# Will this change to a Trainium2 kernel pass its check?

The kernel runs 3 model parts in a row (fnetl, yuan, dsdec) on the 8 cores of one Trainium2 chip. It is written with Tile and Bass and kept as a source tree under src/, which a build step joins into one file. The check builds it, runs it in the instruction-level simulator with the race detector on, and compares the outputs with a reference. The source before the change passes.

## The change

~~~diff
--- a/src/dsdec/stage_enter.py
+++ b/src/dsdec/stage_enter.py
@@ -3,6 +3,7 @@
     nc, a, pe, act, dve = kit.nc, kit.arena, kit.pe, kit.act, kit.dve
     with kit.section("dsdec_enter") as s:
         half = KD // 2
+        kit.warm(s, 4, 3)
         for part in range(2):
             total = a.bank(part, 192)
             for r in range(8):
--- a/src/schedule.py
+++ b/src/schedule.py
@@ -54,10 +54,10 @@
 def dsdec(kit):
     nc, a, send = kit.nc, kit.arena, kit.exchange.send
     stage_cache.prepare_weights(kit)
+    stage_cache.turn_sequence(kit, 1)
     stage_enter.run(kit)
     stage_queries.run(kit)
     send(scatter(a["QS"][:], a["GQ"][:]))
-    stage_cache.turn_sequence(kit, 1)
     stage_cache.turn_sequence(kit, 2)
     stage_attend.run(kit)
     send(scatter(a["CS"][:], a["GC"][:]))
--- a/src/yuan/attend.py
+++ b/src/yuan/attend.py
@@ -103,16 +103,22 @@
     p.values_leave(1, full[1], dve, nc.vector)
     p.values_leave(2, full[2], dve, nc.vector)
     act.hold(nc.tensor, heads[0].raised[1])
-    turned = heads[0].turned_leave(heads[0].turn(), act, nc.scalar)
+    kit.warm(s, 5, 1)
+    full = heads[0].turn()
+    turned = heads[0].turned_leave(full, act, nc.scalar)
     heads[1].normalise()
+    kit.warm(s, 0, 0.6)
     act.hold(nc.tensor, turned)
     for line, count in p.values_out:
         line.hold(nc.tensor, count)
     mixed = heads[0].mix()
-    turned = heads[1].turned_leave(heads[1].turn(), dve, nc.vector)
+    full = heads[1].turn()
+    turned = heads[1].turned_leave(full, dve, nc.vector)
+    kit.warm(s, 0, 0.6)
     pe.hold(nc.scalar, mixed)
     act.tick(nc.scalar.copy(a["MIX"][:, 0, :], a.bank(MIXED[0], T)))
     dve.hold(nc.tensor, turned)
     pe.hold(nc.scalar, heads[1].mix())
+    kit.warm(s, 0, 0.4)
     return act.tick(nc.scalar.copy(a["MIX"][:, 1, :], a.bank(MIXED[1], T)))
 
--- a/src/yuan/stage_attention.py
+++ b/src/yuan/stage_attention.py
@@ -5,7 +5,7 @@
 def run(kit):
     nc, a, pe, act, dve = kit.nc, kit.arena, kit.pe, kit.act, kit.dve
     with kit.section("yuan_attention") as s:
-        kit.warm(s, 7, 5)
+        kit.warm(s, 7, 8)
         mixed = attend.run(kit, s)
         kit.stream.feed(until="WDN", after=(pe, 2))
         act.hold(nc.tensor, mixed)
--- a/src/yuan/stage_ffn.py
+++ b/src/yuan/stage_ffn.py
@@ -10,7 +10,7 @@
         parts = [a[f"IN{part}"][:].rearrange("p r (k t) -> p r k t", k=KD // 2) for part in range(2)]
         made = []
         pool.tick(zero_tail(nc.gpsimd, a["HID"]))
-        kit.warm(s, 7, 5)
+        kit.warm(s, 7, 7)
         def products(m, part):
             first, count = FT[m]
             for k in range(KD // 2):
~~~

## Review

The change adds or lengthens calls of kit.warm in dsdec_enter, yuan attention and yuan_ffn, and moves stage_cache.turn_sequence(kit, 1) earlier. Where is warm defined, and which calls of warm and turn_sequence exist across src/?

~~~text
$ grep -rnE 'warm\(|def turn_sequence|turn_sequence\(|def bank' src
src/schedule.py:60:    stage_cache.turn_sequence(kit, 1)
src/schedule.py:61:    stage_cache.turn_sequence(kit, 2)
src/common/kit.py:20:    def warm(self, s, bank, microseconds):
src/common/arena.py:30:    def bank(self, i, cols, *, rows=128, at=0, dtype=mybir.dt.float32):
src/fnetl/stage_ffn.py:82:        kit.warm(s, BIAS_BANK - 1, 5)
src/fnetl/stage_norm.py:15:        kit.warm(s, 3, 5)
src/dsdec/stage_cache.py:50:def turn_sequence(kit, b):
src/dsdec/stage_ffn.py:11:        kit.warm(s, 5, 4)
src/dsdec/stage_finish.py:7:        kit.warm(s, 4, 4)
src/yuan/stage_ffn.py:13:        kit.warm(s, 7, 5)
src/yuan/stage_attention.py:8:        kit.warm(s, 7, 5)
src/yuan/stage_norm.py:13:        kit.warm(s, 4, 5)
~~~

The grep listed warm at src/common/kit.py:20 and its calls, turn_sequence at src/dsdec/stage_cache.py:50, and bank at src/common/arena.py:30. Which bank bytes does warm write, on which engine, and does it wait on or raise any semaphore?

~~~text
$ cat -n src/common/kit.py | sed -n '1,60p'
1	from src.common.arena import Arena
2	from src.common.exchange import Exchange
3	from src.common.lines import Line
4	from src.common.section import Section
5	from src.common.stream import Stream
6	class Kit:
7	    def __init__(self, tc, ins, outs):
8	        self.tc, self.nc, self.ins, self.outs = tc, tc.nc, ins, outs
9	        nc = tc.nc
10	        self.pe = Line(tc, nc.tensor, "pe")
11	        self.act = Line(tc, nc.scalar, "act")
12	        self.dve = Line(tc, nc.vector, "dve")
13	        self.pool = Line(tc, nc.gpsimd, "pool")
14	        self.lines = (self.pe, self.act, self.dve, self.pool)
15	        self.arena = Arena(nc)
16	        self.stream = Stream(tc)
17	        self.exchange = Exchange(tc)
18	    def section(self, name):
19	        return Section(self, name)
20	    def warm(self, s, bank, microseconds):
21	        nc, zero = self.nc, self.arena["ZERO"]
22	        for _ in range(round(microseconds / 0.11)):
23	            ins = nc.tensor.matmul(self.arena.bank(bank, 256), zero[:, :128], zero[:], start=True, stop=True)
24	        self.pe.tick(ins)
25	        s.ends(self.pe, zero)
~~~

Kit.warm issues matmuls into columns 0 to 255 of the given bank with start=True, waits on nothing itself, ticks the pe Line once and calls s.ends(pe, ZERO). In src/yuan/attend.py, a file of the diff, which banks hold which live results?

~~~text
$ cat -n src/yuan/attend.py | sed -n '1,80p'
1	from concourse import mybir
2	from src.common.constants import CAUSAL
3	from src.yuan.config import T, TT
4	from src.yuan.project import Projection, keys, queries
5	ACTF, ALU, AX = mybir.ActivationFunctionType, mybir.AluOpType, mybir.AxisListType
6	SCORES = ((4, 5, 6), (7, 0, 1))
7	TURNED, MIXED = (5, 6), (2, 3)
8	STARTS = (0, 320, 520)
9	class Head:
10	    def __init__(self, kit, head):
11	        self.kit, self.head = kit, head
12	        stat = kit.arena["STAT"][:, 16 + 16 * head : 32 + 16 * head]
13	        self.low, self.total, self.rate = (stat[:, 3 * j : 3 * j + 3] for j in range(3))
14	        self.scored, self.found, self.raised, self.scaled = [], [], [], []
15	    def weights(self, i):
16	        first, rows = TT[i]
17	        return self.kit.arena["P"][:rows, self.head, i, : first + rows]
18	    def score(self):
19	        kit, nc, a = self.kit, self.kit.nc, self.kit.arena
20	        k, q, ident = keys(kit, self.head), queries(kit, self.head), a["CB"]
21	        for i, (first, rows) in enumerate(TT):
22	            s = a.bank(SCORES[self.head][i], first + rows, rows=rows)
23	            nc.tensor.matmul(s, q[:, first : first + rows], k[:, : first + rows], start=True, stop=False)
24	            causal = ident[:rows, CAUSAL : CAUSAL + rows]
25	            ins = nc.tensor.matmul(s[:, first : first + rows], ident[:rows, :rows], causal, start=False, stop=True)
26	            self.scored.append(kit.pe.tick(ins))
27	    def maxima(self):
28	        kit, nc = self.kit, self.kit.nc
29	        for i, (first, rows) in enumerate(TT):
30	            kit.pe.hold(nc.vector, self.scored[i])
31	            s = kit.arena.bank(SCORES[self.head][i], first + rows, rows=rows)
32	            self.found.append(kit.dve.tick(nc.vector.tensor_reduce(self.low[:rows, i : i + 1], s, AX.X, ALU.max, negate=True)))
33	    def exponentials(self):
34	        kit, nc = self.kit, self.kit.nc
35	        for i, (first, rows) in enumerate(TT):
36	            kit.dve.hold(nc.scalar, self.found[i])
37	            s = kit.arena.bank(SCORES[self.head][i], first + rows, rows=rows)
38	            ins = nc.scalar.activation(
39	                self.weights(i), s, ACTF.Exp, bias=self.low[:rows, i : i + 1], accum_out=self.total[:rows, i : i + 1]
40	            )
41	            self.raised.append(kit.act.tick(ins))
42	    def normalise(self):
43	        kit, nc = self.kit, self.kit.nc
44	        for i, (_, rows) in enumerate(TT):
45	            kit.act.hold(nc.vector, self.raised[i])
46	            kit.dve.tick(nc.vector.reciprocal(self.rate[:rows, i : i + 1], self.total[:rows, i : i + 1]))
47	        for i, (_, rows) in enumerate(TT):
48	            kit.dve.hold(nc.vector, kit.dve.n - 2 + i if i == 0 else kit.dve.n)
49	            w = self.weights(i)
50	            self.scaled.append(kit.dve.tick(nc.vector.tensor_scalar_mul(w, w, self.rate[:rows, i : i + 1])))
51	    def turn(self):
52	        kit, nc, a = self.kit, self.kit.nc, self.kit.arena
53	        flat = a.bank(TURNED[self.head], 600, dtype=mybir.dt.bfloat16)
54	        for i, (first, rows) in enumerate(TT):
55	            kit.dve.hold(nc.tensor, self.scaled[i])
56	            for j in range(i + 1):
57	                at, cols = STARTS[j] + first - TT[j][0], TT[j][1]
58	                block = a["P"][:rows, self.head, i, TT[j][0] : TT[j][0] + cols]
59	                ins = nc.tensor.transpose(flat[:cols, at : at + rows], block, a["CB"][:rows, :rows])
60	        return kit.pe.tick(ins)
61	    def turned_leave(self, full, line, engine):
62	        kit, a = self.kit, self.kit.arena
63	        copy = kit.nc.scalar.copy if line is kit.act else kit.nc.vector.tensor_copy
64	        flat = a.bank(TURNED[self.head], 600, dtype=mybir.dt.bfloat16)
65	        kit.pe.hold(engine, full)
66	        for j, (first, rows) in enumerate(TT):
67	            ins = copy(a["PTT"][:rows, self.head, j, : T - first], flat[:rows, STARTS[j] : STARTS[j] + T - first])
68	        return line.tick(ins)
69	    def mix(self):
70	        a, out = self.kit.arena, self.kit.arena.bank(MIXED[self.head], T)
71	        for j, (first, rows) in enumerate(TT):
72	            v = a["V"][:rows, j, 128 * self.head : 128 * self.head + 128]
73	            ins = self.kit.nc.tensor.matmul(out[:, first:], v, a["PTT"][:rows, self.head, j, : T - first], start=j == 0, stop=j == 2)
74	        return self.kit.pe.tick(ins)
75	def run(kit, s):
76	    nc, a, pe, act, dve = kit.nc, kit.arena, kit.pe, kit.act, kit.dve
77	    p, heads = Projection(kit), [Head(kit, 0), Head(kit, 1)]
78	    p.raw(0)
79	    p.raw(1)
80	    p.turn(0)
~~~

Lines 6-7 put head 1 scores in banks 7, 0 and 1 and the turned weights in 5 and 6; exponentials on nc.scalar reads score banks. The printout stopped at line 80. In the remaining body of run in src/yuan/attend.py, which waits of nc.tensor stand before the new bank 5 and bank 0 warms?

~~~text
$ cat -n src/yuan/attend.py | sed -n '75,120p'
75	def run(kit, s):
76	    nc, a, pe, act, dve = kit.nc, kit.arena, kit.pe, kit.act, kit.dve
77	    p, heads = Projection(kit), [Head(kit, 0), Head(kit, 1)]
78	    p.raw(0)
79	    p.raw(1)
80	    p.turn(0)
81	    p.raw(2)
82	    p.turn(1)
83	    p.raw(3)
84	    s.ends(pe, *a.get("GZ", "WK", "WQ"))
85	    p.turn(2)
86	    act.hold(nc.tensor, p.turned[1])
87	    heads[0].score()
88	    heads[0].maxima()
89	    heads[0].exponentials()
90	    p.turn(3)
91	    act.hold(nc.tensor, p.turned[3])
92	    dve.hold(nc.tensor, p.products[3])
93	    heads[1].score()
94	    heads[1].maxima()
95	    kit.pool.hold(nc.tensor, p.by_block)
96	    full = [p.values(0), p.values(1)]
97	    act.hold(nc.tensor, heads[0].raised[0])
98	    full.append(p.values(2))
99	    s.ends(pe, *a.get("GZC", "WV"))
100	    heads[0].normalise()
101	    heads[1].exponentials()
102	    p.values_leave(0, full[0], act, nc.scalar)
103	    p.values_leave(1, full[1], dve, nc.vector)
104	    p.values_leave(2, full[2], dve, nc.vector)
105	    act.hold(nc.tensor, heads[0].raised[1])
106	    turned = heads[0].turned_leave(heads[0].turn(), act, nc.scalar)
107	    heads[1].normalise()
108	    act.hold(nc.tensor, turned)
109	    for line, count in p.values_out:
110	        line.hold(nc.tensor, count)
111	    mixed = heads[0].mix()
112	    turned = heads[1].turned_leave(heads[1].turn(), dve, nc.vector)
113	    pe.hold(nc.scalar, mixed)
114	    act.tick(nc.scalar.copy(a["MIX"][:, 0, :], a.bank(MIXED[0], T)))
115	    dve.hold(nc.tensor, turned)
116	    pe.hold(nc.scalar, heads[1].mix())
117	    return act.tick(nc.scalar.copy(a["MIX"][:, 1, :], a.bank(MIXED[1], T)))
~~~

Of the two heads' raised and scaled counts, nc.tensor holds only head 0's before the first warm(s, 0, 0.6), beside the projection's counts, while head 1's scores in bank 0 are read by heads[1].exponentials on nc.scalar. Hazards: (a) bank 0 overwritten under that read; (b) bank 5 warm; (c) bank 4 and bank 7 warms; (d) turn_sequence(1) moved; (e) pe counts, including after=(pe, 2). How does Line order these?

~~~text
$ grep -rnE '.*' src/common/lines.py
1:class Line:
2:    def __init__(self, tc, engine, name):
3:        self.engine = engine
4:        self.sem = tc.alloc_semaphore(f"line_{name}")
5:        self.n = 0
6:    def tick(self, instruction):
7:        instruction.then_inc(self.sem, 1)
8:        self.n += 1
9:        return self.n
10:    def hold(self, engine, count=None):
11:        engine.wait_ge(self.sem, self.n if count is None else count)
12:    def chain(self):
13:        self.engine.wait_ge(self.sem, self.n)
~~~

Line.hold is a wait_ge on the count given, or on the line's current count if none is given, and a tick adds one, so extra ticks move later counts but not the ones already returned; chain makes the line's own engine wait for its current count. attend.py line 4 imports Projection from src/yuan/project.py. Which banks do raw, turn and values use, and do values share bank 5 or bank 0 with the new warms?

~~~text
$ cat -n src/yuan/project.py | sed -n '1,80p'
1	from concourse import mybir
2	from src.common.constants import TURN_Y
3	from src.yuan.config import KZ, SCALE, T, TT
4	MULT = mybir.AluOpType.mult
5	ORDER = (("WK", 0), ("WQ", 0), ("WK", 1), ("WQ", 1))
6	RAW, TURNED, VALUES = (0, 1), (2, 3), (2, 3, 4)
7	class Projection:
8	    def __init__(self, kit):
9	        self.kit, a = kit, kit.arena
10	        self.z = a["GZ"][:].rearrange("p r (k t) -> p r k t", k=KZ)
11	        self.products, self.turns, self.turned, self.values_out = [], [], [], []
12	        by_block = a["GZC"][:].rearrange("p k (r t) -> p k r t", r=8)
13	        self.by_block = kit.pool.tick(kit.nc.gpsimd.tensor_copy(by_block, self.z.rearrange("p r k t -> p k r t")))
14	    def raw(self, j):
15	        kit, (name, head) = self.kit, ORDER[j]
16	        nc, a, pe, dve = kit.nc, kit.arena, kit.pe, kit.dve
17	        if j >= 2:
18	            dve.hold(nc.tensor, self.products[j - 2])
19	        out = a.bank(RAW[j % 2], T)
20	        for k in range(KZ):
21	            w = a[name][:, k, 128 * head : 128 * head + 128]
22	            ins = nc.tensor.matmul(out, w, self.z[:, :, k, :], start=k == 0, stop=k == KZ - 1)
23	        pe.hold(nc.vector, pe.tick(ins))
24	        if j >= 2:
25	            pe.hold(nc.vector, self.turns[j - 2])
26	        ab = a["AB"][:, j % 2]
27	        nc.vector.tensor_tensor(ab[:, 0, :], out, a["COS2"][:], MULT)
28	        self.products.append(dve.tick(nc.vector.tensor_tensor(ab[:, 1, :], out, a["SIN2"][:], MULT)))
29	    def turn(self, j):
30	        kit = self.kit
31	        nc, a, pe, act, dve = kit.nc, kit.arena, kit.pe, kit.act, kit.dve
32	        if j >= 2:
33	            act.hold(nc.tensor, self.turned[j - 2])
34	        dve.hold(nc.tensor, self.products[j])
35	        out, ab = a.bank(TURNED[j % 2], T), a["AB"][:, j % 2]
36	        nc.tensor.matmul(out, a["CB"][:, :128], ab[:, 0, :], start=True, stop=False)
37	        ins = nc.tensor.matmul(out, a["CB"][:, TURN_Y : TURN_Y + 128], ab[:, 1, :], start=False, stop=True)
38	        self.turns.append(pe.tick(ins))
39	        pe.hold(nc.scalar, self.turns[j])
40	        scale = SCALE if ORDER[j][0] == "WQ" else 1.0
41	        self.turned.append(act.tick(nc.scalar.mul(a["QK"][:, j, :], out, scale)))
42	    def values(self, i):
43	        kit, (first, count) = self.kit, TT[i]
44	        out = kit.arena.bank(VALUES[i], 256, rows=count)
45	        for k in range(KZ):
46	            z = kit.arena["GZC"][:, k, first : first + count]
47	            ins = kit.nc.tensor.matmul(out, z, kit.arena["WV"][:, k, :], start=k == 0, stop=k == KZ - 1)
48	        return kit.pe.tick(ins)
49	    def values_leave(self, i, full, line, engine):
50	        kit, count = self.kit, TT[i][1]
51	        copy = kit.nc.scalar.copy if line is kit.act else kit.nc.vector.tensor_copy
52	        kit.pe.hold(engine, full)
53	        self.values_out.append((line, line.tick(copy(kit.arena["V"][:count, i, :], kit.arena.bank(VALUES[i], 256, rows=count)))))
54	def keys(kit, head):
55	    return kit.arena["QK"][:, ORDER.index(("WK", head)), :]
56	def queries(kit, head):
57	    return kit.arena["QK"][:, ORDER.index(("WQ", head)), :]
~~~

Values lie in banks 2, 3 and 4, so none of the new warms in attend.py meets them; bank 0's raw products are held before head 1's scores at lines 91-93. The unheld reader left is head 1's exponential on nc.scalar. How does the simulator's race detector in lib decide that two accesses race: by ordering through semaphores or by times?

~~~text
$ grep -rnE '[Vv]ector.?clock|happens.before|race_detect|RaceDetect|data race|psum.*race|race.*psum' lib/concourse
(library or docs, not printed)
~~~

The grep named lib/concourse/race_detector.pyi (lines 75, 112, 186) and bass_interp.py but did not show how two accesses are judged. It stays open whether Tile adds a wait of its own. Since every bank comes from Arena.bank at src/common/arena.py:30, are banks raw addresses or tracked tiles?

~~~text
$ cat -n src/common/arena.py | sed -n '1,60p'
1	from concourse import mybir
2	from src.common.plan import PLACES, REGIONS
3	BANK = 512
4	SIZE = {mybir.dt.bfloat16: 2, mybir.dt.float32: 4}
5	class Arena:
6	    def __init__(self, nc):
7	        self.nc, self.placed = nc, {}
8	        total = sum(REGIONS.values())
9	        nc.alloc_sbuf_tensor("arena", [128, total], mybir.dt.uint8, align_bytes=64)
10	        base = nc.sbuf_base - total
11	        self.start = {}
12	        for name, size in REGIONS.items():
13	            self.start[name] = base
14	            base += size
15	        self.touched = set()
16	        self.used = set()
17	        self.banks = [nc.alloc_psum_tensor(f"bank{i}", [128, BANK], mybir.dt.float32) for i in range(8)]
18	    def __getitem__(self, name):
19	        self.used.add(name)
20	        if name not in self.placed:
21	            region, offset, shape, dtype = PLACES[name]
22	            size = SIZE[dtype]
23	            for n in shape[1:]:
24	                size *= n
25	            assert offset + size <= REGIONS[region], (name, offset + size, REGIONS[region])
26	            self.placed[name] = self.nc.alloc_sbuf_tensor_at(name, list(shape), dtype, offset=self.start[region] + offset)
27	        return self.placed[name]
28	    def get(self, *names):
29	        return [self[name] for name in names]
30	    def bank(self, i, cols, *, rows=128, at=0, dtype=mybir.dt.float32):
31	        self.touched.add(i)
32	        whole = self.banks[i][:]
33	        return (whole if dtype == mybir.dt.float32 else whole.bitcast(dtype))[:rows, at : at + cols]
~~~

Arena.bank returns a slice of one raw PSUM tensor per index with no wait of its own, so hazard (a) rests on the holds; ZERO's place is not shown here. The diff also moves turn_sequence(kit, 1) ahead of stage_enter.run and adds bank 4 there. In src/dsdec/stage_cache.py, which engines, banks and waits does turn_sequence use?

~~~text
$ cat -n src/dsdec/stage_cache.py | sed -n '1,80p'
1	from concourse import mybir
2	from src.common.constants import IDENT, TURN_D
3	from src.common.layout import cols
4	from src.common.stream import Load
5	from src.dsdec.config import KC, TILES
6	ALU, BF = mybir.AluOpType, mybir.dt.bfloat16
7	def turn_tiles(kit, banks, jobs):
8	    nc, a, pe = kit.nc, kit.arena, kit.pe
9	    left = []
10	    for n, (dst, tiles, rows) in enumerate(jobs):
11	        if n >= len(banks):
12	            line, count = left[n - len(banks)]
13	            line.hold(nc.tensor, count)
14	        width = 128 * len(tiles)
15	        out = a.bank(banks[n % len(banks)], width, rows=rows, dtype=BF)
16	        for j, tile in enumerate(tiles):
17	            ins = nc.tensor.transpose(out[:, 128 * j : 128 * j + 128], tile, a["CB"][:, :128])
18	        line, engine = (kit.dve, nc.vector) if n % 2 else (kit.act, nc.scalar)
19	        copy = nc.vector.tensor_copy if n % 2 else nc.scalar.copy
20	        pe.hold(engine, pe.tick(ins))
21	        left.append((line, line.tick(copy(dst, out))))
22	def prepare_weights(kit):
23	    nc, a, pe, act, dve = kit.nc, kit.arena, kit.pe, kit.act, kit.dve
24	    with kit.section("dsdec_prepare") as s:
25	        nc.vector.memset(a["M3S"][:], 0.0)
26	        nc.vector.memset(a["QP"][:], 0.0)
27	        dve.tick(nc.vector.memset(a["QS"][:], 0.0))
28	        s.ends(dve, a["QS"])
29	        turn = nc.vector.tensor_scalar_mul(a["M3"][:64, 64:128], a["CB"][:64, TURN_D : TURN_D + 64], a["TURN3"][:64, 1:2])
30	        dve.tick(turn)
31	        dve.chain()
32	        m3, cos = a["M3"][:64, 0:64], a["TURN3"][:64, 0:1]
33	        rotation = nc.vector.scalar_tensor_tensor(m3, a["CB"][:64, IDENT : IDENT + 64], cos, a["M3"][:64, 64:128], ALU.mult, ALU.add)
34	        dve.hold(nc.scalar, dve.tick(rotation))
35	        kit.stream.aside(nc.scalar, [Load("M3S", a["M3S"], a["M3S"][8:72, :], m3)])
36	        s.at(kit.stream.side, kit.stream.side_count, (a["M3"],))
37	        jobs = [(a["WUKT"][:, h, :], [a["WUK"][:, k, 128 * h : 128 * h + 128] for k in range(KC)], 128) for h in range(2)]
38	        turn_tiles(kit, (0, 1, 2, 3), jobs + sequence_jobs(kit, 0))
39	        s.last()
40	        s.ends(pe, *a.get("WUK", "LAT", "ROT", "CB"))
41	        s.ends(act, *a.get("WUKT", "LATT", "ROTT"))
42	        s.ends(dve, *a.get("WUKT", "LATT", "ROTT", "QP", "M3", "M3S", "TURN3"))
43	        s.ends_all(pe, act, dve)
44	def sequence_jobs(kit, b):
45	    a, jobs = kit.arena, []
46	    for k in range(KC):
47	        tiles = [a["LAT"][:, b, t, cols(k)] for t in range(TILES)]
48	        jobs.append((a["LATT"][:, k, b, :], tiles, 128))
49	    return jobs + [(a["ROTT"][:64, b, :], [a["ROT"][:, b, t, :] for t in range(TILES)], 64)]
50	def turn_sequence(kit, b):
51	    a, pe, act, dve = kit.arena, kit.pe, kit.act, kit.dve
52	    with kit.section(f"dsdec_turn{b}") as s:
53	        turn_tiles(kit, (0, 1, 2, 3), sequence_jobs(kit, b))
54	        s.last()
55	        s.ends(pe, *a.get("LAT", "ROT", "CB"))
56	        s.ends(act, *a.get("LATT", "ROTT"))
57	        s.ends(dve, *a.get("LATT", "ROTT"))
58	        s.ends_all(pe, act, dve)
~~~

turn_sequence uses banks 0 to 3, CB, LAT, ROT, LATT and ROTT on nc.tensor, nc.scalar and nc.vector, in its own section, closed by s.last and s.ends_all. prepare_weights already writes LATT and ROTT for sequence 0. kit.py line 4 imports Section from src/common/section. What does a section wait for at its start, and what do ends and last guard?

~~~text
$ cat -n src/common/section.py | sed -n '1,80p'
1	class Section:
2	    def __init__(self, kit, name):
3	        self.kit, self.done = kit, {}
4	        self.guard = kit.tc.tile_critical(name=name, done=self.done)
5	    def __enter__(self):
6	        for line in self.kit.lines:
7	            line.n = 0
8	        self.kit.arena.touched.clear()
9	        self.kit.arena.used.clear()
10	        self.kit.stream.enter(self)
11	        self.guard.__enter__()
12	        return self
13	    def ends(self, line, *tensors):
14	        self.at(line.sem, line.n, tensors)
15	    def ends_all(self, *lines):
16	        for line in lines:
17	            self.ends(line, *(self.kit.arena.banks[i] for i in sorted(self.kit.arena.touched)))
18	    def at(self, sem, value, tensors):
19	        self.done.setdefault((sem, value), []).extend(t[:] for t in tensors)
20	    def last(self):
21	        for line in self.kit.lines:
22	            if line.n:
23	                line.chain()
24	                line.tick(line.engine.nop())
25	                self.at(line.sem, line.n, ())
26	    def __exit__(self, *exc):
27	        listed = {t.name for tensors in self.done.values() for t in tensors}
28	        missing = {name for name in self.kit.arena.used if self.kit.arena.placed[name].name not in listed}
29	        assert exc[0] or not missing, f"done= leaves out {sorted(missing)}: the section would drain"
30	        for line in self.kit.lines:
31	            assert exc[0] or not line.n or (line.sem, line.n) in self.done, "last() is missing"
32	        return self.guard.__exit__(*exc)
~~~

Section resets the line counts, opens tile_critical with the done list, and asserts that used tiles are listed; the waits it shows inside a section are the chains of last(), each before a nop, and none of them stands ahead of the bank 0 warm, so hazard (a) stays. Following the first hunk: in src/dsdec/stage_enter.py, which banks, tiles and ends surround the added bank 4 warm, and is its touched bank listed at the end?

~~~text
$ cat -n src/dsdec/stage_enter.py | sed -n '1,45p'
1	from src.dsdec.config import KD
2	def run(kit):
3	    nc, a, pe, act, dve = kit.nc, kit.arena, kit.pe, kit.act, kit.dve
4	    with kit.section("dsdec_enter") as s:
5	        half = KD // 2
6	        for part in range(2):
7	            total = a.bank(part, 192)
8	            for r in range(8):
9	                ins = nc.tensor.matmul(total, a["CB"][:, :128], a[f"GX{part}"][:, r, :], start=r == 0, stop=r == 7)
10	            line, engine = (act, nc.scalar) if part else (dve, nc.vector)
11	            copy = nc.scalar.copy if part else nc.vector.tensor_copy
12	            pe.hold(engine, pe.tick(ins))
13	            s.ends(pe, a[f"GX{part}"])
14	            x = a["X3T"][:, half * part : half * part + half, :]
15	            line.tick(copy(x, total.rearrange("p (m t) -> p m t", m=half)))
16	            s.ends(line, a["X3T"])
17	        kit.stream.feed(20, after=(pe, pe.n))
18	        s.last()
19	        s.ends(pe, a["CB"])
20	        s.ends_all(pe, act, dve)
~~~

Bank 4 is touched only by the added warm in dsdec_enter among lines 1-20; the parts take banks 0 and 1, ends_all lists touched banks, and feed uses the grown pe.n. For hazard (a): does a page under docs state whether an unordered write and read count as a race even when their times happen not to overlap?

~~~text
$ grep -rnE '[Rr]ace (detector|detection)|[Dd]ata race|\braces?\b' docs
(library or docs, not printed)
~~~

The docs grep pointed to docs/trainium-docs/memories/02-psum.md line 206: unordered accesses by two engines to one PSUM bank and quadrant are reported whatever their bytes, which answers the question of times for (a). Hazard (a) should then fire on the lines read. What the streams and tile places decide for the moved turn_sequence was not opened. Does the check report a race on bank 0?

## Verdict

1. The change adds warms, lengthens two and moves turn_sequence(kit, 1). Kit.warm (kit.py:20-25) writes columns 0-255 of a bank on nc.tensor and waits for nothing.
2. Bank 5 warm: head 0's score 1 lies there (attend.py:6). The hold on heads[0].raised[1] (line 105) stands ahead, and raised[1] follows found[1] (line 36). Values use banks 2, 3, 4 (project.py:6). Closed.
3. First bank 0 warm: SCORES[1][1] is bank 0. heads[1].exponentials reads it on nc.scalar (attend.py:37-41, 101). Ahead of the warm nc.tensor has held head 0's raised[0], raised[1] and scaled (97, 105, 55). Head 0's scaled follows head 0's raised (45) and, in nc.vector order, head 1's maxima (94, 100), not head 1's exponentials. The hold on turned, which follows those exponentials on nc.scalar, comes after the warm. Previously nothing after head 1's scores wrote bank 0 in the function run of src/yuan/attend.py. Write and read are unordered: it fires, as a bank conflict.
4. Later bank 0 warms follow heads[1].turn, which holds heads[1].scaled, hence heads[1].raised. Closed.
5. Counts: Line.tick returns explicit counts (lines.py:6-11); (pe, 2) remains raw(0), after one warm tick. Closed.
6. dsdec_enter: bank 4 is listed by ends_all; banks 0 and 1 carry the work. Open: how Stream and Tile order the moved turn_sequence, and other users of bank 7. Both weigh less than step 3.

Forecast: data race.

## The check

~~~text
tile_stack_fnetl_yuan_dsdec.py: 41 modules, 1753 lines
E   concourse.bass_interp.WorkerRaceCondition: Worker process crashed during simulation: 1 (exit code 1), 2 (exit code 1), 3 (exit code 1), 4 (exit code 1), 5 (exit code 1), 6 (exit code 1), 7 (exit code 1), 8 (exit code 1)
E   Worker 1 raised bass_rust.PsumBankConflict: PSUM bank conflict (core 0): PE WRITE(bank0) and the earlier Activation READ(bank0) both use PSUM bank 0, partitions 0-31, and nothing orders them: the earlier instruction is Activation instruction #83 and engine PE is only synchronized with Activation instructions through #81. Two engines may not access one 2048-byte PSUM bank within the same 32-partition quadrant at the same time, reads included and whether or not their bytes overlap (here partitions 0-119 on Activation and 0-127 on PE): the bank is one single-ported RAM per partition and the hardware does not arbitrate. On trn2 the NEFF runs to completion and NRT reports TRAINIUM_NC_ERROR_TYPE_PSUM_COLLISION (NRT_EXEC_COMPLETED_WITH_ERR, code 1004), a colliding read can return corrupted data and a colliding Activation or DVE write is mostly dropped; measured for every pairing of a PE write, an Activation read or write and a DVE read or write in one block, clean across quadrants and across banks. Order the two with a semaphore wait, or put them on different banks. (neuron-cc's schedul
E   Prior Instruction I-1501 : ACT Activation wait:S[line_pe]>=36 out=[dt.bfloat16@timed_kernel/P_1434_set+1280:[[1920, 120], [1, 240]], dt.float32@timed_kernel/STAT_503_set+36:[[64, 120], [1, 1]]] in=[dt.float32@bank0_set:[[512, 120], [1, 240]], dt.float32@timed_kernel/STAT_503_set+33:[[64, 120], [1, 1]], 1, 0] func=ActivationFunctionType.Exp  update:S[line_act]++1 layer=timed_kernel
E   Current Instruction I-1547 :  PE Matmult out=[dt.float32@bank0_set:[[512, 128], [1, 256]]] in=[dt.bfloat16@timed_kernel/ZERO_175_set:[[256, 128], [1, 256]], dt.bfloat16@timed_kernel/ZERO_175_set:[[256, 128], [1, 128]]] start_tensor_calc=True stop_tensor_calc=True tile_size=(128, 128) tile_position=(0, 0)  layer=timed_kernel
E   Prior READ AP: PhysicalAccessPattern(ap=[[512, 120], [1, 240]], offset=0, dtype=dt.float32, dynamic_ap_info=None, memref='bank0', memsetref='bank0_set', shape_register=None, bass_ap=None)
E   Current WRITE AP: PhysicalAccessPattern(ap=[[512, 128], [1, 256]], offset=0, dtype=dt.float32, dynamic_ap_info=None, memref='bank0', memsetref='bank0_set', shape_register=None, bass_ap=None)
E   Prior Instruction Traceback:
E     File "test_sim_stack_fnetl_yuan_dsdec.py", line 1161, in test_tile_stack_fnetl_yuan_dsdec
E       _rtest()
E     File "test_sim_stack_fnetl_yuan_dsdec.py", line 867, in test_tile_stack_fnetl_yuan_dsdec
E       _ret = tile_stack_fnetl_yuan_dsdec_kernel(tc, ins, outs)
E     File "src/main.py:5, in tile_stack_fnetl_yuan_dsdec_kernel
E       schedule__run(tc, ins, outs)
E     File "src/schedule.py:25, in schedule__run
E       schedule__yuan(kit)
E     File "src/schedule.py:45, in schedule__yuan
E       yuan_stage_attention__run(kit)
E     File "src/yuan/stage_attention.py:9, in yuan_stage_attention__run
E       mixed = yuan_attend__run(kit, s)
E     File "src/yuan/attend.py:101, in yuan_attend__run
E       heads[1].exponentials()
E     File "src/yuan/attend.py:38, in exponentials
E       ins = nc.scalar.activation(
E   Current Instruction Traceback:
E     File "test_sim_stack_fnetl_yuan_dsdec.py", line 1161, in test_tile_stack_fnetl_yuan_dsdec
E       _rtest()
E     File "test_sim_stack_fnetl_yuan_dsdec.py", line 867, in test_tile_stack_fnetl_yuan_dsdec
E       _ret = tile_stack_fnetl_yuan_dsdec_kernel(tc, ins, outs)
E     File "src/main.py:5, in tile_stack_fnetl_yuan_dsdec_kernel
E       schedule__run(tc, ins, outs)
E     File "src/schedule.py:25, in schedule__run
E       schedule__yuan(kit)
E     File "src/schedule.py:45, in schedule__yuan
E       yuan_stage_attention__run(kit)
E     File "src/yuan/stage_attention.py:9, in yuan_stage_attention__run
E       mixed = yuan_attend__run(kit, s)
E     File "src/yuan/attend.py:110, in yuan_attend__run
E       kit.warm(s, 0, 0.6)
E     File "src/common/kit.py:23, in warm
E       ins = nc.tensor.matmul(self.arena.bank(bank, 256), zero[:, :128], zero[:], start=True, stop=True)
E   (The other workers' errors are in this exception's `raised`, and on stderr.)
1 failed
~~~

## Finding the cause

The check answered yes: nothing orders PE's write to bank 0, from kit.warm at line 110 of src/yuan/attend.py, after the Activation read at line 101, #83 being the prior read and #81 the reach. Bank 6, head 0's third score bank, is a candidate. In lines 93-123 of the changed attend.py, which holds precede line 110, and what touches bank 6 next?

~~~text
$ cat -n src/yuan/attend.py | sed -n '87,125p'
87	    heads[0].score()
88	    heads[0].maxima()
89	    heads[0].exponentials()
90	    p.turn(3)
91	    act.hold(nc.tensor, p.turned[3])
92	    dve.hold(nc.tensor, p.products[3])
93	    heads[1].score()
94	    heads[1].maxima()
95	    kit.pool.hold(nc.tensor, p.by_block)
96	    full = [p.values(0), p.values(1)]
97	    act.hold(nc.tensor, heads[0].raised[0])
98	    full.append(p.values(2))
99	    s.ends(pe, *a.get("GZC", "WV"))
100	    heads[0].normalise()
101	    heads[1].exponentials()
102	    p.values_leave(0, full[0], act, nc.scalar)
103	    p.values_leave(1, full[1], dve, nc.vector)
104	    p.values_leave(2, full[2], dve, nc.vector)
105	    act.hold(nc.tensor, heads[0].raised[1])
106	    kit.warm(s, 5, 1)
107	    full = heads[0].turn()
108	    turned = heads[0].turned_leave(full, act, nc.scalar)
109	    heads[1].normalise()
110	    kit.warm(s, 0, 0.6)
111	    act.hold(nc.tensor, turned)
112	    for line, count in p.values_out:
113	        line.hold(nc.tensor, count)
114	    mixed = heads[0].mix()
115	    full = heads[1].turn()
116	    turned = heads[1].turned_leave(full, dve, nc.vector)
117	    kit.warm(s, 0, 0.6)
118	    pe.hold(nc.scalar, mixed)
119	    act.tick(nc.scalar.copy(a["MIX"][:, 0, :], a.bank(MIXED[0], T)))
120	    dve.hold(nc.tensor, turned)
121	    pe.hold(nc.scalar, heads[1].mix())
122	    kit.warm(s, 0, 0.4)
123	    return act.tick(nc.scalar.copy(a["MIX"][:, 1, :], a.bank(MIXED[1], T)))
~~~

The lines showed that the hold at 105 and the waits inside heads[0].turn precede line 110, and that heads[1].turn at 115 is the next use of bank 6 in that stretch. This patch moves that one warm to bank 6, whose head 0 scores those waits cover. Does the race on bank 0 go, and does anything behind it then surface?

The message names a PE write to bank 0 and the earlier Activation read of bank 0, ordered only through Activation instruction #81, while the read is #83. The write is kit.warm(s, 0, 0.6) at line 110 of src/yuan/attend.py; the read is head 1's second exponential, from line 101. Kit.warm waits for nothing. The holds ahead cover head 0's raised[1] (line 105) and head 0's scaled counts inside turn, which follow head 0's raised counts; none covers head 1's raised[1]. The hold on turned, which would cover it in nc.scalar order, is at line 111, after the warm. Bank 6 holds head 0's third scores, whose exponential is covered by scaled[2] in heads[0].turn, so a warm there is ordered.

~~~diff
--- a/src/yuan/attend.py
+++ b/src/yuan/attend.py
@@ -107,7 +107,7 @@
     full = heads[0].turn()
     turned = heads[0].turned_leave(full, act, nc.scalar)
     heads[1].normalise()
-    kit.warm(s, 0, 0.6)
+    kit.warm(s, 6, 0.6)
     act.hold(nc.tensor, turned)
     for line, count in p.values_out:
         line.hold(nc.tensor, count)
~~~

The bank 0 conflict should be gone, and the check likely passes: bank 6 is read by head 0's third exponential before scaled[2], and heads[1].turn writes it later on the same engine. Left unread are the stream and the tile places that the moved turn_sequence meets.

~~~text
tile_stack_fnetl_yuan_dsdec.py: 41 modules, 1753 lines
Relative error of output 0 in the simulator: 2.731e-03
Relative error of output 1 in the simulator: 6.265e-03
Relative error of output 2 in the simulator: 7.225e-03
1 passed
~~~

## Why

The change failed in src/yuan/attend.py at the first kit.warm(s, 0, 0.6), line 110. Bank 0 holds head 1's second scores, which heads[1].exponentials (line 101) reads on nc.scalar; kit.warm writes the bank on nc.tensor and waits for nothing. Of the two heads' raised and scaled counts, the nc.tensor holds before it cover only head 0's, and the hold on turned comes one line later. The check raised PsumBankConflict: PE was synchronized with Activation through #81, while the read was #83. Moving that one warm to bank 6, with the rest of the change kept, passed.

In these runs of attend.py, a PE write to a bank that had held scores passed where an earlier wait covered that bank's own exponential, and failed where the waits ahead covered only the other head's exponentials.

Read before the verdict: src/common/kit.py:1-60, src/yuan/attend.py:1-80, src/yuan/attend.py:75-120, src/yuan/project.py:1-80, src/common/arena.py:1-60, src/dsdec/stage_cache.py:1-80, src/common/section.py:1-80, src/dsdec/stage_enter.py:1-45.
